# Will this change to a Trainium2 kernel pass its check?

The kernel runs 3 model parts in a row (gemma, jetmoe, whisper) on the 8 cores of one Trainium2 chip. It is written with Tile and Bass and kept as a source tree under src/, which a build step joins into one file. The check builds it, runs it in the instruction-level simulator with the race detector on, and compares the outputs with a reference. The source before the change passes.

## The change

~~~diff
--- a/src/jetmoe/body.py
+++ b/src/jetmoe/body.py
@@ -5,7 +5,7 @@
 from src.common.sync import section, shift_code
 from src.jetmoe.combine import finish_sums, hand_on, send_rows, start_sums
 from src.jetmoe.config import (
-    AHEAD, BATCHES, COMPLETE, DOWN, E, LAST, N_GROUPS, N_PIECES, SEND_BEHIND, SENDS, TB,
+    AHEAD, BATCHES, COMPLETE, DOWN, E, LAST, N_GROUPS, N_PIECES, SEND_BEHIND, SENDS, SHARED_AT, TB,
 )
 from src.jetmoe.dispatch import (
     evacuate_gathered, evacuate_half, evacuate_tile, gather_tile, norm_scales, slot_scales_prepare, sum_squares,
@@ -13,13 +13,12 @@
 )
 from src.jetmoe.down import copy_rows, cut_windows, down_pieces, turn_windows
 from src.jetmoe.overflow import recompute_dense
-from src.jetmoe.plan import LATE
+from src.jetmoe.plan import DOWN_BANKS, LATE
 from src.jetmoe.route import load_slots_in_use, load_window_starts
-from src.jetmoe.routed import (
-    Projection, activate_gate, gate_projection, multiply_up, up_projection_rest, up_projection_start,
-)
+from src.jetmoe.routed import activate_gate, gate_projection, multiply_up, up_projection
 from src.jetmoe.shared import (
-    shared_activate, shared_gather_send, shared_products, shared_rows_exchange, shared_turn, take_shared_rows,
+    shared_activate, shared_down_bank, shared_down_products, shared_gather_send, shared_products, shared_rows_exchange,
+    shared_turn, take_shared_rows,
 )
 LEAP = {DVE: 22, ACT: 160, POOL: 203}
 def preload(k, function):
@@ -34,8 +33,8 @@
         "squares:0 transpose:0 gather:0 take:0",
         "transpose:1 gather:1 half:1:0:act half:1:1:dve squares:1 preload:silu",
         "products:0",
-        """norms:0:2 products:1 activate:0 activate:1 squares:2 transpose:2 gather:2 take:2 norms:2:3 products:2
-        turn:0 turn:1 activate:2""",
+        """norms:0:2 products:1 activate:0 activate:1 squares:2 transpose:2 gather:2 turn:0 turn:1 take:2 norms:2:3
+        products:2 activate:2""",
     )
     play(k, order[step], STAGES)
     if step == TB - 1:
@@ -48,36 +47,37 @@
     k.hidden += shared_gather_send(k, 1)
 def connect_hidden(k):
     k.hidden_tiles()
-    k.ex_hidden = open_exchange(k, [k.hs_all], 6, 0, "b", patient=False)
+    k.ex_hidden = open_exchange(k, [k.hs_all], 6, 1, "b", patient=False)
 def connect(k, following):
     k.received_tiles(following)
     remote = [k.s_recv, *k.y_recv, k.following]
     k.ex = open_exchange(k, remote, SENDS, 1, "a", patient=False)
 def shared_expert(k):
     play(k, "load_slots", STAGES)
-def gate_section(k, p):
+def gate_up_section(k, p):
     nc = k.nc
-    with section(k.tc, "gate") as done:
+    with section(k.tc, "gate_up") as done:
         k.shape_reg = nc.tensor.shape_register(0)
         nc.tensor.move_shape([k.shape_reg], [[(1, k.n_slots)]])
         shared_activate(k, TB - 1, p)
         gate_projection(k, p)
         activate_gate(k, p)
-        used = [k.hsT[-1], k.hs_last, k.sg_last, k.rstd, k.c.ident, k.sg, k.hT, k.rs_wide, k.pick, k.slot_rstd, *k.bank]
-        done(p.tile3, 4, *used, *k.ring.read())
-def up_start_section(k, p):
-    with section(k.tc, "up_start") as done:
-        p.up = Projection(k, p, 1)
-        up_projection_start(k, p)
-        done(p.started, 1, k.hT, *k.bank, *k.ring.read())
-def up_section(k, p):
-    with section(k.tc, "up") as done:
-        up_projection_rest(k, p)
+        up_projection(k, p)
+        multiply_up(k, p)
+        used = [k.hsT[-1], k.hs_last, k.sg_last, k.rstd, k.c.ident, k.rs_wide, k.pick, k.slot_rstd]
+        done(p.tile3, 4, *used, k.hid, *k.bank, *k.ring.read())
+        done(p.upped, N_BANKS, k.sg, k.hT)
+def down_start_section(k, p):
+    with section(k.tc, "down_start") as done:
+        p.down = Reader(k.ring, k.nc.tensor, p, 2 * N_PIECES, len(DOWN), P, spent=p.spent)
+        down_pieces(k, p, range(SHARED_AT))
+        k.nc.tensor.wait_ge(p.upped, N_BANKS)
+        for b in range(TB):
+            shared_down_products(k, p, b)
         take_shared_rows(k, p)
-        multiply_up(k, p)
-        done(p.sent, TB, k.s_send, k.hs_all, k.wsd)
-        done(p.summed, TB, k.hid, k.c.zeros, *k.bank, *k.ring.read())
-        done(p.upped, N_BANKS, k.sg, k.hT)
+        done(p.sent, TB, k.s_send, k.hs_all, k.wsd, *(shared_down_bank(k, b) for b in range(2)))
+        summing = [k.bank[b] for b, (first, _) in enumerate(DOWN_BANKS) if first < DOWN[0][3]]
+        done(p.summed, TB, k.hid, *summing, *k.ring.read())
 def down_section(k, p):
     with section(k.tc, "down") as done:
         for i, groups in enumerate(BATCHES):
@@ -85,8 +85,7 @@
         done(p.rows[N_GROUPS - 1], 2, k.yw, k.c.ident, k.hid, *k.bank)
         for n, i in enumerate(k.ring.last_pieces()):
             done(p.spent, n + 1, k.ring.slots[i % k.ring.n])
-        p.down = Reader(k.ring, k.nc.tensor, p, 2 * N_PIECES, len(DOWN), P, spent=p.spent)
-        down_pieces(k, p, range(0, COMPLETE[0] + 2))
+        down_pieces(k, p, range(SHARED_AT, COMPLETE[0] + 2))
         turn_windows(k, p, 0)
         turn_windows(k, p, 1)
         down_pieces(k, p, range(COMPLETE[0] + 2, len(DOWN)))
@@ -101,13 +100,12 @@
         k.nc.gpsimd.wait_ge(k.ring.freed, SEND_BEHIND)
 def routed_expert(k):
     p = k.p
-    gate_section(k, p)
+    gate_up_section(k, p)
     k.hidden += shared_gather_send(k, 2)
     load_window_starts(k)
-    up_start_section(k, p)
     for arrival in k.hidden:
         k.ex_hidden.arrive(arrival)
-    up_section(k, p)
+    down_start_section(k, p)
     k.free("hs_all")
 def overflow_check(k):
     flag = k.nc.values_load(k.flag[:], min_val=0, max_val=N_CORES * E + E)
@@ -115,6 +113,7 @@
         recompute_dense(k)
 def down_and_sums(k, between):
     shared_rows_exchange(k)
+    k.ex_hidden.settle()
     written = {DVE: k.hid, ACT: k.s_send, POOL: k.rstd}
     shift_code(k.nc, {which: (n, written[which]) for which, n in LEAP.items()})
     down_section(k, k.p)
--- a/src/jetmoe/config.py
+++ b/src/jetmoe/config.py
@@ -21,7 +21,7 @@
 N_PIECES = ND * F // PIECE
 BLOCKS_PER_PIECE = PIECE // P
 RING = 12
-UP_START = 11
+SHARED_AT = 4
 BANKWISE = 3
 GROUPS = ((0, 6), (6, 4), (10, 3), (13, 3))
 N_GROUPS = len(GROUPS)
--- a/src/jetmoe/layer.py
+++ b/src/jetmoe/layer.py
@@ -57,6 +57,6 @@
         return self.tile(name + "_last" * (i == LAST), f"{name}{i}", [P, 2, batch_width(i)])
 class Pipeline(Signals):
     def __init__(self, k):
-        names = ("started", "tile3", "scales", "gated", "silu", "scaled", "upped", "filled", "summed", "taken", "sent", "spent")
+        names = ("tile3", "scales", "gated", "silu", "scaled", "upped", "filled", "summed", "sent", "spent")
         super().__init__(k.sems, *names, **dict.fromkeys(("full", "cut", "turned", "rows"), N_GROUPS))
 
--- a/src/jetmoe/routed.py
+++ b/src/jetmoe/routed.py
@@ -3,10 +3,10 @@
 from src.common.ring import Reader, Sums, spans
 from src.common.sync import in_turn
 from src.jetmoe.config import (
-    BANKWISE, BLOCKS_PER_PIECE, CAP, ND, NF, N_PIECES, PER_BANK, STRIDE, TB, UP_START,
+    BANKWISE, BLOCKS_PER_PIECE, CAP, ND, NF, N_PIECES, PER_BANK, STRIDE, TB,
 )
 from src.jetmoe.dispatch import slot_scales
-from src.jetmoe.shared import shared_down_products, shared_turn
+from src.jetmoe.shared import shared_turn
 def slots_matmul(k, out, lhsT, rhs, first, **how):
     if not first:
         out, rhs = (ap.shape_from_register(k.shape_reg) for ap in (out, rhs))
@@ -23,8 +23,7 @@
             before.pop((j, f), lambda: None)()
             start, last = j == 0 and sums.opens(f), j == ND - 1
             mm = slots_matmul(k, sums[f], piece[:, ts(at, P)], k.hT[:, j, :], j == 0, start=start, stop=last)
-            sems = [p.started] if (self.phase, j, f) == (1, 0, 0) else []
-            self.reader.took(i, mm, *sems, *[p.filled] * (last and sums.completes(f)))
+            self.reader.took(i, mm, *[p.filled] * (last and sums.completes(f)))
         assert not before
 def hidden_sums(k):
     return Sums(k.bank, spans(NF, PER_BANK), CAP, STRIDE)
@@ -42,22 +41,11 @@
     projection.run(rows(3, 5, range(last)))
     wait(p.scales, 2)
     projection.run(rows(3, 5, (last,)) + rows(5, ND, range(NF)))
-def up_projection_start(k, p):
+def up_projection(k, p):
     wait = k.nc.tensor.wait_ge
     freed = {(0, PER_BANK * b): lambda b=b: wait(p.gated, b + 1) for b in range(N_BANKS)}
     order = [(j, f) for first, n in hidden_sums(k).spans for j in range(BANKWISE) for f in range(first, first + n)]
-    p.up.run(order + [(j, f) for j in range(BANKWISE, UP_START) for f in range(NF)], freed)
-def up_projection_rest(k, p):
-    for b in range(TB):
-        j = UP_START + b
-        p.up.run([(j, f) for f in range(NF - 1)])
-        if b:
-            k.nc.tensor.wait_ge(p.sent, b)
-        p.up.run([(j, NF - 1)])
-        shared_down_products(k, p, b)
-    j = UP_START + TB
-    p.up.run([(j, f) for f in range(NF)], {(j, NF - 1): lambda: k.nc.tensor.wait_ge(p.sent, TB)})
-    p.up.run([(j, f) for j in range(UP_START + TB + 1, ND) for f in range(NF)])
+    Projection(k, p, 1).run(order + [(j, f) for j in range(BANKWISE, ND) for f in range(NF)], freed)
 def activate_gate(k, p):
     sums, nc = hidden_sums(k), k.nc
     def scale(dst, src):
--- a/src/jetmoe/shared.py
+++ b/src/jetmoe/shared.py
@@ -45,30 +45,27 @@
     nj, tokens, mine = P // 16, slice(*HIDDEN[n]), k.hsT[n]
     return [
         k.ex_hidden.everyone(
-            k.hs_all[:, js, tokens], src, "R (j i) f -> S (R i) j f", sizes={"j": js.stop - js.start}, tracked=False,
-            later=True,
+            k.hs_all[:, js, tokens], src, "R (j i) f -> S (R i) j f", sizes={"j": js.stop - js.start}, later=True,
         )
         for src, js in ((mine[:, 0, :], slice(0, nj)), (mine[0:FSB, 1, :], slice(nj, FSJ)))
     ]
-def shared_down_place(k):
-    return k.bank[N_BANKS - 1][:, 512 - DSL : 512]
+def shared_down_bank(k, b):
+    return k.bank[N_BANKS - 2 + b % 2]
+def shared_down_place(k, b):
+    return shared_down_bank(k, b)[:, ts(b // 2, DSL)]
 def shared_down_products(k, p, b):
+    if b >= 2:
+        k.nc.tensor.wait_ge(p.sent, b - 1)
     for j in range(FSJ):
         mm = k.nc.tensor.matmul(
-            shared_down_place(k), k.hs_all[:, j, ts(b, P)], k.wsd[:, j, :],
-            start=False, stop=j == FSJ - 1, skip_group_check=True,
+            shared_down_place(k, b), k.hs_all[:, j, ts(b, P)], k.wsd[:, j, :],
+            start=b < 2 and j == 0, stop=j == FSJ - 1, skip_group_check=True,
         )
         p(mm, *[p.summed] * (j == FSJ - 1))
 def take_shared_rows(k, p):
-    nc = k.nc
     for b in range(TB):
-        nc.scalar.wait_ge(p.summed, b + 1)
-        copy = take(nc, ACT, k.s_send[:, b, :], shared_down_place(k))
-        if b < TB - 1:
-            copy.then_inc(p.taken, 1)
-            nc.scalar.wait_ge(p.taken, b + 1)
-            copy = nc.scalar.activation(shared_down_place(k), k.c.zero_columns(DSL), AF.Copy)
-        copy.then_inc(p.sent, 1)
+        k.nc.scalar.wait_ge(p.summed, b + 1)
+        take(k.nc, ACT, k.s_send[:, b, :], shared_down_place(k, b)).then_inc(p.sent, 1)
 def shared_rows_exchange(k):
     rows = k.s_recv[:].rearrange("m (r f) -> m r f", r=N_CORES)
     k.ex.everyone(rows, k.s_send[:], rearrange="R (S i) b f -> S (i b) R f")
~~~

## Review

The diff moves the shared-expert down products to two banks, k.bank[N_BANKS-2] and k.bank[N_BANKS-1], and drops the zeroing copy and p.taken. This look, from the shared.py hunk, asks how the present file names hs_all, the shared_turn place, and the code around shared_gather_send and take_shared_rows.

~~~text
$ cat -n src/jetmoe/shared.py | sed -n '1,80p'
1	from src.common.hw import ACT, AF, ALU, BF16, N_BANKS, N_CORES, P, ts
2	from src.common.products import accumulate, take, transpose_all
3	from src.jetmoe.config import DSL, FSA, FSB, FSJ, FSL, HIDDEN, ND, TB
4	def shared_bank(k, b):
5	    return k.bank[(0, 7)[b % 2]]
6	def shared_products(k, b):
7	    out = shared_bank(k, b)[:, 0 : 2 * FSL].rearrange("p (n f) -> p n f", n=2)
8	    k.products.append(accumulate(k.nc, out, [(k.xT[:, j, ts(b, P)], k.ws[:, :, j, :]) for j in range(ND)]))
9	def shared_activate(k, b, p=None):
10	    nc, bank = k.nc, shared_bank(k, b)
11	    rs = k.rstd[:, b : b + 1]
12	    def by_block(ap):
13	        return ap.rearrange("p (i j) -> p j i", j=FSJ)
14	    sg, hs = (k.sg_s, k.hs[b]) if p is None else (k.sg_last, k.hs_last)
15	    act = nc.scalar.activation(sg[:], bank[:, 0:FSL], AF.Silu, scale=rs)
16	    if p is not None:
17	        act.then_inc(p.tile3, 1)
18	        nc.vector.wait_ge(p.tile3, 1)
19	    mult = nc.vector.scalar_tensor_tensor(
20	        hs[:].rearrange("p (j i) -> p j i", j=FSJ), by_block(bank[:, FSL : 2 * FSL]), rs, by_block(sg[:]),
21	        ALU.mult, ALU.mult,
22	    )
23	    if p is not None:
24	        mult.then_inc(p.tile3, 1)
25	def turned_place(k, b):
26	    bank, at = ((7, 0), (7, 2 * P), (0, 0), (7, 0))[b]
27	    return k.bank[bank][:].bitcast(BF16)[:, at : at + 2 * P]
28	def shared_turn(k, b, p=None):
29	    nc, tb, hs = k.nc, turned_place(k, b), k.hs[b] if p is None else k.hs_last
30	    if p is not None:
31	        nc.tensor.wait_ge(p.tile3, 2)
32	    turn = transpose_all(
33	        nc, k.c.ident[:], [(tb[:, 0:P], hs[:, 0:FSA]), (tb[0:FSB, P : 2 * P], hs[:, FSA:FSL])]
34	    )
35	    if p is not None:
36	        turn.then_inc(p.tile3, 1)
37	        nc.scalar.wait_ge(p.tile3, 3)
38	    n = next(n for n, (_, last) in enumerate(HIDDEN) if b * P < last)
39	    mine, at = k.hsT[n], slice(b * P - HIDDEN[n][0], (b + 1) * P - HIDDEN[n][0])
40	    take(nc, ACT, mine[:, 0, at], tb[:, 0:P])
41	    copy = take(nc, ACT, mine[0:FSB, 1, at], tb[0:FSB, P : 2 * P])
42	    if p is not None:
43	        copy.then_inc(p.tile3, 1)
44	def shared_gather_send(k, n):
45	    nj, tokens, mine = P // 16, slice(*HIDDEN[n]), k.hsT[n]
46	    return [
47	        k.ex_hidden.everyone(
48	            k.hs_all[:, js, tokens], src, "R (j i) f -> S (R i) j f", sizes={"j": js.stop - js.start}, tracked=False,
49	            later=True,
50	        )
51	        for src, js in ((mine[:, 0, :], slice(0, nj)), (mine[0:FSB, 1, :], slice(nj, FSJ)))
52	    ]
53	def shared_down_place(k):
54	    return k.bank[N_BANKS - 1][:, 512 - DSL : 512]
55	def shared_down_products(k, p, b):
56	    for j in range(FSJ):
57	        mm = k.nc.tensor.matmul(
58	            shared_down_place(k), k.hs_all[:, j, ts(b, P)], k.wsd[:, j, :],
59	            start=False, stop=j == FSJ - 1, skip_group_check=True,
60	        )
61	        p(mm, *[p.summed] * (j == FSJ - 1))
62	def take_shared_rows(k, p):
63	    nc = k.nc
64	    for b in range(TB):
65	        nc.scalar.wait_ge(p.summed, b + 1)
66	        copy = take(nc, ACT, k.s_send[:, b, :], shared_down_place(k))
67	        if b < TB - 1:
68	            copy.then_inc(p.taken, 1)
69	            nc.scalar.wait_ge(p.taken, b + 1)
70	            copy = nc.scalar.activation(shared_down_place(k), k.c.zero_columns(DSL), AF.Copy)
71	        copy.then_inc(p.sent, 1)
72	def shared_rows_exchange(k):
73	    rows = k.s_recv[:].rearrange("m (r f) -> m r f", r=N_CORES)
74	    k.ex.everyone(rows, k.s_send[:], rearrange="R (S i) b f -> S (i b) R f")
~~~

Present lines show shared tiles turn through banks 7 and 0 (line 26), products sit in banks 0 or 7 (line 5), and hs_all gathers are tracked=False now. The diff's body.py hunk moves turn:0 and turn:1 ahead of take:2 and products:2. This look asks what the whole step order and the sections are.

~~~text
$ cat -n src/jetmoe/body.py | sed -n '22,101p'
22	    shared_activate, shared_gather_send, shared_products, shared_rows_exchange, shared_turn, take_shared_rows,
23	)
24	LEAP = {DVE: 22, ACT: 160, POOL: 203}
25	def preload(k, function):
26	    k.nc.scalar.preload_act_table(dict(silu=AF.Silu)[function])
27	STAGES = dict(
28	    preload=preload, squares=sum_squares, transpose=transpose_tile, gather=gather_tile, take=evacuate_tile, half=evacuate_half,
29	    norms=norm_scales, prepare_scales=slot_scales_prepare, gathered=evacuate_gathered,
30	    products=shared_products, activate=shared_activate, turn=shared_turn, load_slots=load_slots_in_use,
31	)
32	def early_tiles(k, step):
33	    order = (
34	        "squares:0 transpose:0 gather:0 take:0",
35	        "transpose:1 gather:1 half:1:0:act half:1:1:dve squares:1 preload:silu",
36	        "products:0",
37	        """norms:0:2 products:1 activate:0 activate:1 squares:2 transpose:2 gather:2 take:2 norms:2:3 products:2
38	        turn:0 turn:1 activate:2""",
39	    )
40	    play(k, order[step], STAGES)
41	    if step == TB - 1:
42	        k.hidden = shared_gather_send(k, 0)
43	def last_tile(k):
44	    order = """
45	        squares:3 transpose:3 gather:3 half:3:0:dve norms:3:4 half:3:1:dve turn:2 products:3 gathered prepare_scales
46	    """
47	    play(k, order, STAGES)
48	    k.hidden += shared_gather_send(k, 1)
49	def connect_hidden(k):
50	    k.hidden_tiles()
51	    k.ex_hidden = open_exchange(k, [k.hs_all], 6, 0, "b", patient=False)
52	def connect(k, following):
53	    k.received_tiles(following)
54	    remote = [k.s_recv, *k.y_recv, k.following]
55	    k.ex = open_exchange(k, remote, SENDS, 1, "a", patient=False)
56	def shared_expert(k):
57	    play(k, "load_slots", STAGES)
58	def gate_section(k, p):
59	    nc = k.nc
60	    with section(k.tc, "gate") as done:
61	        k.shape_reg = nc.tensor.shape_register(0)
62	        nc.tensor.move_shape([k.shape_reg], [[(1, k.n_slots)]])
63	        shared_activate(k, TB - 1, p)
64	        gate_projection(k, p)
65	        activate_gate(k, p)
66	        used = [k.hsT[-1], k.hs_last, k.sg_last, k.rstd, k.c.ident, k.sg, k.hT, k.rs_wide, k.pick, k.slot_rstd, *k.bank]
67	        done(p.tile3, 4, *used, *k.ring.read())
68	def up_start_section(k, p):
69	    with section(k.tc, "up_start") as done:
70	        p.up = Projection(k, p, 1)
71	        up_projection_start(k, p)
72	        done(p.started, 1, k.hT, *k.bank, *k.ring.read())
73	def up_section(k, p):
74	    with section(k.tc, "up") as done:
75	        up_projection_rest(k, p)
76	        take_shared_rows(k, p)
77	        multiply_up(k, p)
78	        done(p.sent, TB, k.s_send, k.hs_all, k.wsd)
79	        done(p.summed, TB, k.hid, k.c.zeros, *k.bank, *k.ring.read())
80	        done(p.upped, N_BANKS, k.sg, k.hT)
81	def down_section(k, p):
82	    with section(k.tc, "down") as done:
83	        for i, groups in enumerate(BATCHES):
84	            done(p.rows[groups[-1]], 2, k.y_send[i])
85	        done(p.rows[N_GROUPS - 1], 2, k.yw, k.c.ident, k.hid, *k.bank)
86	        for n, i in enumerate(k.ring.last_pieces()):
87	            done(p.spent, n + 1, k.ring.slots[i % k.ring.n])
88	        p.down = Reader(k.ring, k.nc.tensor, p, 2 * N_PIECES, len(DOWN), P, spent=p.spent)
89	        down_pieces(k, p, range(0, COMPLETE[0] + 2))
90	        turn_windows(k, p, 0)
91	        turn_windows(k, p, 1)
92	        down_pieces(k, p, range(COMPLETE[0] + 2, len(DOWN)))
93	        turn_windows(k, p, 2)
94	        turn_windows(k, p, 3)
95	        for which in (DVE, ACT):
96	            for groups in ((0, 1), (2, 3)):
97	                for g in groups:
98	                    cut_windows(k, p, g, which)
99	                for g in groups:
100	                    copy_rows(k, p, g, which)
101	        k.nc.gpsimd.wait_ge(k.ring.freed, SEND_BEHIND)
~~~

Lines 58-80 of body.py gave the sections: the gate section listed the banks under tile3 at 4, and the up section listed sg and hT under upped at N_BANKS. The diff's down_start section calls down_pieces before its own wait on upped. This look, from the section and open_exchange names, asks where both, down_pieces, multiply_up and DOWN_BANKS are defined.

~~~text
$ grep -rnE 'def (section|open_exchange|down_pieces|multiply_up|everyone|settle|arrive|play|take|in_turn|shift_code)\b|DOWN_BANKS|DOWN\b|SHARED_AT|class (Reader|Sums|Signals|Ring|Exchange)|everyone\(|arrive\(|settle\(|HIDDEN\b' src
src/jetmoe/down.py:5:from src.jetmoe.config import CAP, COMPLETE, DOWN, GROUPS, NF, N_GROUPS, PER_BANK, STRIDE, WIN, in_batch
src/jetmoe/down.py:6:from src.jetmoe.plan import CUT_BANKS, DOWN_BANKS, TURN_BANKS
src/jetmoe/down.py:9:    return Sums(k.bank, DOWN_BANKS, CAP, STRIDE)
src/jetmoe/down.py:11:    _, rows, col, cols = DOWN[n]
src/jetmoe/down.py:15:def down_pieces(k, p, pieces):
src/jetmoe/down.py:18:        row, _, col, cols = DOWN[n]
src/jetmoe/down.py:34:    at, n = DOWN_BANKS[b]
src/jetmoe/body.py:8:    AHEAD, BATCHES, COMPLETE, DOWN, E, LAST, N_GROUPS, N_PIECES, SEND_BEHIND, SENDS, TB,
src/jetmoe/body.py:88:        p.down = Reader(k.ring, k.nc.tensor, p, 2 * N_PIECES, len(DOWN), P, spent=p.spent)
src/jetmoe/body.py:92:        down_pieces(k, p, range(COMPLETE[0] + 2, len(DOWN)))
src/jetmoe/body.py:109:        k.ex_hidden.arrive(arrival)
src/jetmoe/body.py:136:    k.ex.settle()
src/jetmoe/body.py:139:    k.ex.arrive(k.rows[i])
src/jetmoe/config.py:31:DOWN = [(r, 2, 0, 10) for r in range(0, 22, 2)] + [(r, min(5, 22 - r), 10, 6) for r in range(0, 22, 5)]
src/jetmoe/config.py:35:HIDDEN = ((0, 2 * P), (2 * P, 3 * P), (3 * P, T))
src/jetmoe/layer.py:6:    BATCHES, CAP, D, DSL, FSJ, FSL, HIDDEN, IN_SBUF, LAST, ND, NF, N_GROUPS, OWN, PIECE, RING, T, TB, batch_width,
src/jetmoe/layer.py:29:        self.hsT = [self.tile("hsT", f"hsT{n}", [P, 2, last - first]) for n, (first, last) in enumerate(HIDDEN)]
src/jetmoe/shared.py:3:from src.jetmoe.config import DSL, FSA, FSB, FSJ, FSL, HIDDEN, ND, TB
src/jetmoe/shared.py:38:    n = next(n for n, (_, last) in enumerate(HIDDEN) if b * P < last)
src/jetmoe/shared.py:39:    mine, at = k.hsT[n], slice(b * P - HIDDEN[n][0], (b + 1) * P - HIDDEN[n][0])
src/jetmoe/shared.py:45:    nj, tokens, mine = P // 16, slice(*HIDDEN[n]), k.hsT[n]
src/jetmoe/shared.py:47:        k.ex_hidden.everyone(
src/jetmoe/shared.py:74:    k.ex.everyone(rows, k.s_send[:], rearrange="R (S i) b f -> S (i b) R f")
src/jetmoe/plan.py:42:DOWN_BANKS = ((0, 3), (3, 3), (6, 2), (8, 2), (10, 3), (13, 3))
src/jetmoe/routed.py:72:def multiply_up(k, p):
src/jetmoe/loads.py:6:from src.jetmoe.config import DOWN, DSL, E, FSJ, FSL, ND, N_PIECES, OWN, PIECE, ROWS, TB
src/jetmoe/loads.py:31:    return pieces + [Piece(v[:, r : r + nr, c * P : (c + nc) * P], (nr, nc * P)) for r, nr, c, nc in DOWN]
src/whisper/body.py:33:    k.bg.settle()
src/whisper/body.py:118:    k.ex.settle()
src/whisper/columns.py:56:    k.ex.everyone(
src/whisper/self_attn.py:90:    k.ex.everyone(k.MC[:], k.mixC[:], "R (s q) t -> S (R s) q t", sizes=dict(s=16, q=2))
src/schedule.py:38:        gemma.ex_out.settle()
src/gemma/body.py:76:    k.ex.settle()
src/gemma/oproj.py:48:    k.ex.everyone(k.h_main[t][:].rearrange("p (R j) q -> p R j q", j=2), a[:], "R p j q -> S p R j q")
src/common/sync.py:16:def section(tc, name, after=None):
src/common/sync.py:29:def shift_code(nc, nops):
src/common/sync.py:37:def in_turn(completed, jobs, first=0):
src/common/sync.py:41:class Signals:
src/common/products.py:14:def take(nc, which, dst, src):
src/common/stream.py:18:    def section(self, name, loads, after=None, in_flight=lambda i: SLOTS):
(59 lines in all)
~~~

plan.py line 42 maps down sums over banks 0 to 5, config.py line 31 gives the first eleven pieces columns 0 to 9, and sync.py line 16 holds section. The hazard is down pieces reading hid and overwriting up sums before upped. This look asks which waits down_pieces itself performs.

~~~text
$ cat -n src/jetmoe/down.py | sed -n '1,70p'
1	import concourse.bass as bass
2	from src.common.hw import ACT, BF16, DVE, N_CORES, P, engine, ts
3	from src.common.products import take
4	from src.common.ring import Sums
5	from src.jetmoe.config import CAP, COMPLETE, DOWN, GROUPS, NF, N_GROUPS, PER_BANK, STRIDE, WIN, in_batch
6	from src.jetmoe.plan import CUT_BANKS, DOWN_BANKS, TURN_BANKS
7	from src.jetmoe.routed import slots_matmul
8	def down_sums(k):
9	    return Sums(k.bank, DOWN_BANKS, CAP, STRIDE)
10	def down_order(n):
11	    _, rows, col, cols = DOWN[n]
12	    groups = [GROUPS[g] for g in range(N_GROUPS) if COMPLETE[g] == n]
13	    spans = [range(first - col, first - col + count) for first, count in groups] or [range(cols)]
14	    return [(a, c) for span in spans for a in range(rows) for c in span]
15	def down_pieces(k, p, pieces):
16	    seen, sums = 0, down_sums(k)
17	    for n in pieces:
18	        row, _, col, cols = DOWN[n]
19	        piece = p.down.piece(n)
20	        ends = {sum(GROUPS[g]) - 1: p.full[g] for g in range(N_GROUPS) if COMPLETE[g] == n}
21	        for a, c in down_order(n):
22	            fb, blk = row + a, col + c
23	            need = max(sums.find(blk)[0], fb // PER_BANK) + 1
24	            if n <= COMPLETE[0] and need > seen:
25	                k.nc.tensor.wait_ge(p.upped, need)
26	                seen = need
27	            w, start, last = piece[:, ts(a * cols + c, P)], fb == 0 and sums.opens(blk), fb == NF - 1
28	            mm = slots_matmul(k, sums[blk], w, k.hid[:, fb, :], fb == 0, start=start, stop=last)
29	            p.down.took(n, mm, *([ends[blk]] if last and blk in ends else ()))
30	def cut_windows(k, p, g, which):
31	    if which not in CUT_BANKS[g]:
32	        return
33	    b, sums = CUT_BANKS[g][which], down_sums(k)
34	    at, n = DOWN_BANKS[b]
35	    engine(k.nc, which).wait_ge(p.full[g], 1)
36	    for c in range(N_CORES):
37	        src = sums.all_of(b)[:, :, bass.ds(k.start_of[c], WIN)].rearrange("p a (u r) -> p a u r", u=2)
38	        last = take(k.nc, which, k.yw[:, at : at + n, :, c, :], src)
39	    last.then_inc(p.cut[g], 1)
40	def turn_windows(k, p, g):
41	    nc = k.nc
42	    first, n = GROUPS[g]
43	    nc.tensor.wait_ge(p.cut[g], len(CUT_BANKS[g]))
44	    if g and TURN_BANKS[g] == TURN_BANKS[g - 1]:
45	        nc.tensor.wait_ge(p.rows[g - 1], 2)
46	    for u, b in enumerate(TURN_BANKS[g]):
47	        tb = k.bank[b][:].bitcast(BF16)
48	        for a in range(n):
49	            mm = nc.tensor.transpose(tb[:, ts(a, P)], k.yw[:, first + a, u].rearrange("p s r -> p (s r)"), k.c.ident[:])
50	            p(mm, *[p.turned[g]] * (a == n - 1))
51	def copy_rows(k, p, g, which):
52	    _, n = GROUPS[g]
53	    u = (DVE, ACT).index(which)
54	    engine(k.nc, which).wait_ge(p.turned[g], u + 1)
55	    i, at = in_batch(g)
56	    src, dst = k.bank[TURN_BANKS[g][u]][:].bitcast(BF16)[:, 0 : n * P], k.y_send[i][:, u, at : at + n * P]
57	    take(k.nc, which, dst, src).then_inc(p.rows[g], 1)
~~~

The same grep placed multiply_up at routed.py line 72, while the diff merges gate and up into one section. This look, from that line, asks in which order hid and the up banks are written and read, and which signal each step increments.

~~~text
$ cat -n src/jetmoe/routed.py | sed -n '8,84p'
8	from src.jetmoe.dispatch import slot_scales
9	from src.jetmoe.shared import shared_down_products, shared_turn
10	def slots_matmul(k, out, lhsT, rhs, first, **how):
11	    if not first:
12	        out, rhs = (ap.shape_from_register(k.shape_reg) for ap in (out, rhs))
13	    return k.nc.tensor.matmul(out, lhsT, rhs, skip_group_check=True, **how)
14	class Projection:
15	    def __init__(self, k, p, phase):
16	        self.k, self.p, self.phase, self.sums = k, p, phase, hidden_sums(k)
17	        self.reader = Reader(k.ring, k.nc.tensor, p, phase * N_PIECES, N_PIECES, P)
18	    def run(self, order, before=()):
19	        k, p, sums, before = self.k, self.p, self.sums, dict(before)
20	        for j, f in order:
21	            i, at = divmod(j * NF + f, BLOCKS_PER_PIECE)
22	            piece = self.reader.piece(i)
23	            before.pop((j, f), lambda: None)()
24	            start, last = j == 0 and sums.opens(f), j == ND - 1
25	            mm = slots_matmul(k, sums[f], piece[:, ts(at, P)], k.hT[:, j, :], j == 0, start=start, stop=last)
26	            sems = [p.started] if (self.phase, j, f) == (1, 0, 0) else []
27	            self.reader.took(i, mm, *sems, *[p.filled] * (last and sums.completes(f)))
28	        assert not before
29	def hidden_sums(k):
30	    return Sums(k.bank, spans(NF, PER_BANK), CAP, STRIDE)
31	def gate_projection(k, p):
32	    last, wait = NF - 1, k.nc.tensor.wait_ge
33	    projection = Projection(k, p, 0)
34	    def rows(first, end, blocks):
35	        return [(j, f) for j in range(first, end) for f in blocks]
36	    projection.run(rows(0, 2, range(last)))
37	    shared_turn(k, TB - 1, p)
38	    projection.run(rows(2, 3, range(last)))
39	    wait(p.tile3, 4)
40	    projection.run(rows(0, 3, (last,)))
41	    slot_scales(k, p, k.bank[N_BANKS - 1][:, STRIDE : STRIDE + CAP])
42	    projection.run(rows(3, 5, range(last)))
43	    wait(p.scales, 2)
44	    projection.run(rows(3, 5, (last,)) + rows(5, ND, range(NF)))
45	def up_projection_start(k, p):
46	    wait = k.nc.tensor.wait_ge
47	    freed = {(0, PER_BANK * b): lambda b=b: wait(p.gated, b + 1) for b in range(N_BANKS)}
48	    order = [(j, f) for first, n in hidden_sums(k).spans for j in range(BANKWISE) for f in range(first, first + n)]
49	    p.up.run(order + [(j, f) for j in range(BANKWISE, UP_START) for f in range(NF)], freed)
50	def up_projection_rest(k, p):
51	    for b in range(TB):
52	        j = UP_START + b
53	        p.up.run([(j, f) for f in range(NF - 1)])
54	        if b:
55	            k.nc.tensor.wait_ge(p.sent, b)
56	        p.up.run([(j, NF - 1)])
57	        shared_down_products(k, p, b)
58	    j = UP_START + TB
59	    p.up.run([(j, f) for f in range(NF)], {(j, NF - 1): lambda: k.nc.tensor.wait_ge(p.sent, TB)})
60	    p.up.run([(j, f) for j in range(UP_START + TB + 1, ND) for f in range(NF)])
61	def activate_gate(k, p):
62	    sums, nc = hidden_sums(k), k.nc
63	    def scale(dst, src):
64	        by_slot = k.slot_rstd[:].rearrange("p (a s) -> p a s", a=1).to_broadcast(list(dst.shape))
65	        return lambda: combine(nc, dst, src, by_slot, ALU.mult)
66	    def silu(values):
67	        return lambda: nc.scalar.activation(values, values, AF.Silu)
68	    gates = [k.sg[:, first : first + n, :] for first, n in sums.spans]
69	    in_turn(p.filled, [(nc.vector, scale(gate, sums.all_of(b)), p.gated) for b, gate in enumerate(gates)])
70	    in_turn(p.gated, [(nc.scalar, silu(gate), p.silu) for gate in gates])
71	    in_turn(p.silu, [(nc.vector, scale(gate, gate), p.scaled) for gate in gates])
72	def multiply_up(k, p):
73	    sums = hidden_sums(k)
74	    k.nc.vector.wait_ge(p.scaled, N_BANKS)
75	    def multiply(b, first, n):
76	        blocks = slice(first, first + n)
77	        return lambda: combine(k.nc, k.hid[:, blocks, :], sums.all_of(b), k.sg[:, blocks, :], ALU.mult)
78	    in_turn(p.filled, [(k.nc.vector, multiply(b, *span), p.upped) for b, span in enumerate(sums.spans)], N_BANKS)
~~~

down.py lines 23-26 wait on upped for both the source hid bank and the destination bank, and routed.py lines 72-78 increment upped per bank after filled. down_pieces for range(SHARED_AT) restarts seen at 0. Open: tile release and merged done calls. What do section, Signals and in_turn do?

~~~text
$ cat -n src/common/sync.py | sed -n '1,75p'
1	from contextlib import contextmanager
2	from concourse import mybir
3	from src.common.hw import SP, engine
4	class Semaphores:
5	    def __init__(self, tc):
6	        self.tc, self.held = tc, {}
7	    def get(self, name):
8	        if name not in self.held:
9	            self.held[name] = self.tc.alloc_semaphore(name)
10	        return self.held[name]
11	    def ring(self, name, n):
12	        return [self.get(f"{name}{i}") for i in range(n)]
13	    def engines(self, *names):
14	        return [self.get(f"by_{name}") for name in names]
15	@contextmanager
16	def section(tc, name, after=None):
17	    listed = {}
18	    def done(sem, value, *tiles):
19	        listed.setdefault((sem, value), []).extend(tile[:] for tile in tiles)
20	    with tc.tile_critical(name=name, done=listed) as inner:
21	        if after is not None:
22	            start_after(tc, inner, after)
23	        yield done
24	def start_after(tc, instruction, earlier, reason="(no reason given)"):
25	    info = mybir.DependencyInfo(mybir.DependencyClass.Sync, mybir.DependencyReason.DATA)
26	    tc.add_manual_dep(instruction, earlier.ins.name, info, reason=reason)
27	def no_wait(tc, later, earlier, reason):
28	    tc.declare_no_dep(later.ins, earlier.ins, reason=reason)
29	def shift_code(nc, nops):
30	    for which, (n, tile) in nops.items():
31	        waiter = engine(nc, which)
32	        for _ in range(n):
33	            waiter.keepalive_nop([waiter.lower_ap(tile[:])])
34	def look_back(nc, *spent, on=SP):
35	    waiter = engine(nc, on)
36	    waiter.keepalive_nop([waiter.lower_ap(tile[:]) for tile in spent])
37	def in_turn(completed, jobs, first=0):
38	    for n, (on, issue, sem) in enumerate(jobs):
39	        on.wait_ge(completed, first + n + 1)
40	        issue().then_inc(sem, 1)
41	class Signals:
42	    def __init__(self, sems, *names, **rings):
43	        self.owed = []
44	        for name in names:
45	            setattr(self, name, sems.get(name))
46	        for name, n in rings.items():
47	            setattr(self, name, sems.ring(name, n))
48	    def __call__(self, instruction, *sems):
49	        queue = [*self.owed, *sems]
50	        if queue:
51	            instruction.then_inc(queue[0], 1)
52	        self.owed = queue[1:]
~~~

The line-41 Signals class attaches increments to instructions and section takes the done lists, but the fourth argument of open_exchange changes from 0 to 1 in connect_hidden and a settle is added. This look, from those names in the diff, asks where open_exchange and its methods live and how each caller uses the fourth argument.

~~~text
$ grep -rnE 'open_exchange|def (everyone|settle|arrive|exchange)|tracked|later=|hs_all|hidden_tiles|hsT|ring\.read|def (read|last_pieces|took|piece|zero_columns)|spent' src
src/jetmoe/body.py:1:from src.common.exchange import open_exchange
src/jetmoe/body.py:50:    k.hidden_tiles()
src/jetmoe/body.py:51:    k.ex_hidden = open_exchange(k, [k.hs_all], 6, 0, "b", patient=False)
src/jetmoe/body.py:55:    k.ex = open_exchange(k, remote, SENDS, 1, "a", patient=False)
src/jetmoe/body.py:66:        used = [k.hsT[-1], k.hs_last, k.sg_last, k.rstd, k.c.ident, k.sg, k.hT, k.rs_wide, k.pick, k.slot_rstd, *k.bank]
src/jetmoe/body.py:67:        done(p.tile3, 4, *used, *k.ring.read())
src/jetmoe/body.py:72:        done(p.started, 1, k.hT, *k.bank, *k.ring.read())
src/jetmoe/body.py:78:        done(p.sent, TB, k.s_send, k.hs_all, k.wsd)
src/jetmoe/body.py:79:        done(p.summed, TB, k.hid, k.c.zeros, *k.bank, *k.ring.read())
src/jetmoe/body.py:87:            done(p.spent, n + 1, k.ring.slots[i % k.ring.n])
src/jetmoe/body.py:88:        p.down = Reader(k.ring, k.nc.tensor, p, 2 * N_PIECES, len(DOWN), P, spent=p.spent)
src/jetmoe/body.py:111:    k.free("hs_all")
src/jetmoe/body.py:124:    k.ex_root = open_exchange(k, k.finished, len(BATCHES), 0, "c")
src/jetmoe/layer.py:28:    def hidden_tiles(self):
src/jetmoe/layer.py:29:        self.hsT = [self.tile("hsT", f"hsT{n}", [P, 2, last - first]) for n, (first, last) in enumerate(HIDDEN)]
src/jetmoe/layer.py:30:        self.hs_all = self.tile("hs_all", "hs_all", [P, FSJ, T])
src/jetmoe/layer.py:60:        names = ("started", "tile3", "scales", "gated", "silu", "scaled", "upped", "filled", "summed", "taken", "sent", "spent")
src/jetmoe/shared.py:39:    mine, at = k.hsT[n], slice(b * P - HIDDEN[n][0], (b + 1) * P - HIDDEN[n][0])
src/jetmoe/shared.py:45:    nj, tokens, mine = P // 16, slice(*HIDDEN[n]), k.hsT[n]
src/jetmoe/shared.py:48:            k.hs_all[:, js, tokens], src, "R (j i) f -> S (R i) j f", sizes={"j": js.stop - js.start}, tracked=False,
src/jetmoe/shared.py:49:            later=True,
src/jetmoe/shared.py:58:            shared_down_place(k), k.hs_all[:, j, ts(b, P)], k.wsd[:, j, :],
src/jetmoe/plan.py:11:    hsT=area("D1", 16384, 2048),
src/jetmoe/plan.py:13:    hs_all=area("F", 0, 11264),
src/jetmoe/routed.py:10:def slots_matmul(k, out, lhsT, rhs, first, **how):
src/jetmoe/routed.py:13:    return k.nc.tensor.matmul(out, lhsT, rhs, skip_group_check=True, **how)
src/jetmoe/combine.py:8:    return k.ex.scatter_rows(k.y_recv[i][:], k.y_send[i][:], later=True)
src/whisper/cross_attn.py:62:        nc.tensor.matmul(k.oT[0:64, :], lhsT=v[0], rhs=k.PT[:, kt, 0:T], **fl)
src/whisper/cross_attn.py:63:        nc.tensor.matmul(k.oT[64:128, :], lhsT=v[1], rhs=k.PT[:, kt, T : 2 * T], **fl)
src/whisper/cross_attn.py:64:        nc.tensor.matmul(k.oC[:, :], lhsT=v[2], rhs=k.PT[:, kt, 2 * T : 240], **fl)
src/whisper/body.py:1:from src.common.exchange import open_exchange
src/whisper/body.py:32:def settle_units(k):
src/whisper/body.py:48:    k.ex = open_exchange(k, received, SENDS, 1, "b", patient=False)
src/whisper/cross_kv.py:41:                    ps[64 * b : 64 * b + 64, :], lhsT=k.w_ck[a // 5][:, a % 5, 128:192],
src/whisper/cross_kv.py:80:def reads(name):
src/whisper/mlp.py:73:            dn[b][:, j - lo, :], lhsT=k.w_down[:, m, j::NK], rhs=k.hid[:, m, :], start=m == 0 and j == lo,
src/whisper/mlp.py:93:def exchange_partials(k):
src/whisper/mlp.py:98:        k.nc.tensor.matmul(ps[:, j::NK], lhsT=k.Y3[:, T * j : T * j + T], rhs=k.every16[:], start=True, stop=True)
src/whisper/columns.py:33:        nc.tensor.matmul(yps[m][:], lhsT=w[:, m::2], rhs=act, start=n == 0, stop=n == len(tiles) - 1)
src/whisper/columns.py:44:        nc.tensor.matmul(gr[:, 0:T], lhsT=raw[:, m, :], rhs=raw[:, m, :], start=m == 0, **fl)
(70 lines in all)
~~~

sync.py lines 16-23 show section passes each listed semaphore and value to tile_critical. The grep named src/common/exchange as the source of open_exchange. The moved turn:0 and turn:1 write bank 7 (line 26 of shared.py) between gather:2 and take:2. Which banks do gather and take use?

~~~text
$ cat -n src/jetmoe/dispatch.py | sed -n '1,78p'
1	from src.common.hw import ACT, ALU, BF16, DVE, F32, P, ts
2	from src.common.norms import power, square_sum
3	from src.common.products import accumulate, take, take_blocks, take_scaled, transpose_all
4	from src.common.ring import Sums, spans
5	from src.common.vectors import feature_blocks, split_high_low
6	from src.jetmoe.config import CAP, D, EPS, ND, PER_BANK, STRIDE, TB
7	def sum_squares(k, b):
8	    junk = k.hT[:].rearrange("p j s -> p (j s)")[:, 0:D]
9	    square_sum(k.nc, k.x[b], k.ssq[:, b : b + 1], junk)
10	def norm_scales(k, first, end):
11	    tiles = slice(first, end)
12	    k.nc.vector.tensor_scalar(
13	        out=k.ssq[:, tiles], in0=k.ssq[:, tiles], scalar1=1.0 / D, scalar2=EPS, op0=ALU.mult, op1=ALU.add
14	    )
15	    power(k.nc, k.rstd[:, tiles], k.ssq[:, tiles], k.c.minus_half[:].to_broadcast([P, end - first]))
16	def half_bank(k, h):
17	    return k.bank[(0, 7)[h]][:].bitcast(BF16).rearrange("p (j t) -> p j t", j=ND // 2)
18	def transpose_tile(k, b):
19	    x = feature_blocks(k.x[b], ND)
20	    transpose_all(k.nc, k.c.ident[:], [(half_bank(k, j // 8)[:, j % 8, :], x[:, j, :]) for j in range(ND)])
21	def evacuate_tile(k, b):
22	    for h in range(2):
23	        evacuate_half(k, b, h, "dve")
24	def evacuate_half(k, b, h, who):
25	    js, which = ts(h, ND // 2), dict(act=ACT, dve=DVE)[who]
26	    take_blocks(k.nc, which, k.xT[:, js, ts(b, P)], half_bank(k, h), k.gT[:, js], wide=which == DVE)
27	def gathered(k):
28	    return Sums(k.bank[1:], spans(ND + 2, PER_BANK), CAP, STRIDE)
29	def spare_columns(k):
30	    return gathered(k)[ND + 1]
31	def gather_tile(k, b):
32	    sums, x = gathered(k), feature_blocks(k.x[b], ND)
33	    for j in range(ND):
34	        k.picked = k.nc.tensor.matmul(
35	            sums[j], x[:, j, :], k.pick[:, b, :],
36	            start=b == 0 and sums.opens(j), stop=b == TB - 1, skip_group_check=True,
37	        )
38	def slot_scales_prepare(k):
39	    terms = [k.small(name, [P, TB]) for name in ("rs_hi", "rs_lo")]
40	    split_high_low(k.nc, [term[:] for term in terms], k.rstd[:])
41	    k.rs_wide = k.small("rs_wide", [P, 2, TB, P])
42	    for n, term in enumerate(terms):
43	        take(k.nc, DVE, k.rs_wide[:, n], term[:].rearrange("p (b o) -> p b o", o=1).to_broadcast([P, TB, P]))
44	    k.slot_rstd = k.small("slot_rstd", [P, CAP], F32)
45	def slot_scales(k, p, out):
46	    pairs = [(k.rs_wide[:, n // TB, n % TB, :], k.pick[:, n % TB, :]) for n in range(2 * TB)]
47	    accumulate(k.nc, out, pairs, start=False, skip_group_check=True).then_inc(p.scales, 1)
48	    k.nc.vector.wait_ge(p.scales, 1)
49	    take(k.nc, DVE, k.slot_rstd[:], out).then_inc(p.scales, 1)
50	def evacuate_gathered(k):
51	    sums = gathered(k)
52	    for j in range(ND):
53	        which = (DVE, ACT)[sums.find(j)[0] % 2]
54	        take_scaled(k.nc, which, k.hT[:, j, :], sums[j], k.gT[:, j : j + 1])
~~~

dispatch.py lines 16-26 put the second half of transpose:2 in bank 7 and read it in take:2, so turn:0 and turn:1 (bf16 columns 0 to 511) would overwrite it: hazard open to firing. Still open: the down Reader now starts in an earlier section. Which pieces and counts do the ring's read, took, last_pieces and Reader use?

~~~text
$ cat -n src/common/ring.py | sed -n '1,80p'
1	from math import prod
2	from typing import NamedTuple
3	from src.common.sync import section
4	class Piece(NamedTuple):
5	    src: object
6	    shape: tuple
7	class Ring:
8	    def __init__(self, program, n, pieces):
9	        self.tc, self.nc, sems = program.tc, program.nc, program.sems
10	        self.fed, self.freed, self.issued = sems.ring("fed", n), sems.get("freed"), sems.get("issued")
11	        self.n, self.pieces, self.slots = n, list(pieces), {}
12	        self.used = {}
13	    def feed(self, name, numbers, after=None):
14	        sync = self.nc.sync
15	        with section(self.tc, name, after) as done:
16	            done(self.issued, 1, *(self.slots[slot] for slot in sorted({i % self.n for i in numbers})))
17	            sync.sem_inc(self.issued, 1)
18	            for i in numbers:
19	                if i >= self.n:
20	                    sync.wait_ge(self.freed, i - self.n + 1)
21	                src, shape = self.pieces[i]
22	                sync.dma_start(out=self._place(i, shape), in_=src).then_inc(self.fed[i % self.n], 16)
23	    def _place(self, i, shape):
24	        dst = self.slots[i % self.n][:, 0 : prod(shape)]
25	        return dst.rearrange("p (a d) -> p a d", a=shape[0]) if len(shape) == 2 else dst
26	    def wait(self, engine, i):
27	        engine.wait_ge(self.fed[i % self.n], 16 * (i // self.n + 1))
28	    def piece(self, i):
29	        self.used[i % self.n] = self.slots[i % self.n]
30	        return self.slots[i % self.n]
31	    def read(self):
32	        used, self.used = list(self.used.values()), {}
33	        return used
34	    def has_later(self, i):
35	        return i + self.n < len(self.pieces)
36	    def last_pieces(self):
37	        return [i for i in range(len(self.pieces)) if not self.has_later(i)]
38	class Sums:
39	    def __init__(self, banks, spans, width, stride):
40	        self.banks, self.spans, self.width, self.stride = banks, spans, width, stride
41	    def find(self, n):
42	        return next((b, n - first) for b, (first, count) in enumerate(self.spans) if first <= n < first + count)
43	    def opens(self, n):
44	        return self.find(n)[1] == 0
45	    def completes(self, n):
46	        b, place = self.find(n)
47	        return place == self.spans[b][1] - 1
48	    def __getitem__(self, n):
49	        b, place = self.find(n)
50	        return self.banks[b][:, place * self.stride : place * self.stride + self.width]
51	    def all_of(self, b):
52	        columns = self.banks[b][:, 0 : self.spans[b][1] * self.stride]
53	        return columns.rearrange("p (a s) -> p a s", s=self.stride)[:, :, 0 : self.width]
54	def spans(count, per_bank):
55	    return [(first, min(per_bank, count - first)) for first in range(0, count, per_bank)]
56	class Reader:
57	    def __init__(self, ring, engine, signal, first, pieces, block, spent=None):
58	        self.ring, self.engine, self.signal, self.first, self.spent = ring, engine, signal, first, spent
59	        self.left = [prod(ring.pieces[first + n].shape) // block for n in range(pieces)]
60	        self.waited = 0
61	    def piece(self, n):
62	        while self.waited <= n:
63	            self.ring.wait(self.engine, self.first + self.waited)
64	            self.waited += 1
65	        return self.ring.piece(self.first + n)
66	    def took(self, n, instruction, *sems):
67	        self.left[n] -= 1
68	        if self.left[n] == 0:
69	            sems = [*sems, self.ring.freed]
70	            if self.spent is not None and not self.ring.has_later(self.first + n):
71	                sems.append(self.spent)
72	        self.signal(instruction, *sems)
~~~

ring.py lines 33-37 and 66-72 give spent to the final ring.n pieces; with RING 12 and 16 down pieces from config.py line 31 that begins at piece 4, equal to SHARED_AT, so spent stays in down. Still open: ex_hidden became tracked, with fourth argument 1 and a settle. What do those do?

~~~text
$ cat -n src/common/exchange.py | sed -n '1,80p'
1	from concourse.kernels.custom_comms import collective
2	from src.common.hw import ALL, ALU, N_CORES, POOL
3	from src.common.topology import arms, increments_to_root
4	RING = 34
5	def open_exchange(k, outs, sends, lanes, stream, patient=True):
6	    program = k.program
7	    n = sends + lanes if program.exchanges else RING
8	    assert sends + lanes <= RING
9	    program.exchanges += 1
10	    block = k.tc.collective(replica_groups=ALL, shared_outs=[o[:] for o in outs], sems=n, stream=stream)
11	    return Exchange(k.tc, block, n - sends - lanes, sends, patient)
12	class Exchange:
13	    def __init__(self, tc, block, spare, sends, patient):
14	        self.tc, self.block, self.patient = tc, block, patient
15	        self.cc = block.__enter__()
16	        slots = list(self.cc.sems)[spare:]
17	        self.arrivals, self.lanes = slots[:sends], slots[sends:]
18	        self.unread = []
19	    def _begin(self, tracked):
20	        lane = None
21	        if tracked:
22	            lane = self.lanes.pop(0)
23	            self.lanes.append(lane)
24	            while self.patient and any(u[0] is lane for u in self.unread):
25	                self._settle_oldest()
26	        return self.arrivals.pop(0), lane
27	    def _sent(self, lane=None, count=0, srcs=()):
28	        if lane is not None:
29	            self.unread.append((lane, count, list(srcs)))
30	        if self.block is not None:
31	            self.block.__exit__(None, None, None)
32	            self.block = None
33	    def meet(self, *outs):
34	        self.cc.wait_entry_barrier(synchronizes=[o[:] for o in outs])
35	        self._sent()
36	    def everyone(self, dst, src, repeat=None, tracked=True, later=False, **pattern):
37	        arrived, lane = self._begin(tracked)
38	        if repeat is not None:
39	            pattern["repeat"] = repeat
40	        inc = self.cc.remote_dma_broadcast_einops(dst, src, remote_sem=arrived, local_sem=lane, **pattern)
41	        self._sent(lane, self.tc.nc.gpsimd.remote_dma_broadcast_local_sem_inc, [src])
42	        if later:
43	            return arrived, inc, dst
44	        self.arrive((arrived, inc, dst))
45	    def gather(self, dst, src):
46	        self.everyone(dst, src, _pattern("R p -> S p R", src))
47	    def gather_rows(self, dst, src):
48	        self.everyone(dst, src, _pattern("R p -> S (R p)", src))
49	    def gather_in_turn(self, dst, src):
50	        self.everyone(dst, src, _pattern("R i -> S (i R)", src))
51	    def scatter(self, dst, src, **how):
52	        return self.everyone(dst, src, rearrange=_pattern("R (S i) -> S i R", src), **how)
53	    def scatter_rows(self, dst, src, **how):
54	        sizes = dict(i=src.shape[0] // N_CORES)
55	        return self.everyone(dst, src, rearrange=_pattern("R (S i) -> S (R i)", src), sizes=sizes, **how)
56	    def scatter_blocks(self, dst, src, **how):
57	        i, blocks = src.shape[0] // N_CORES, src.rearrange("p (c f) -> p c f", c=N_CORES)
58	        return self.everyone(dst, blocks, rearrange="R (S i) c f -> S (c i) R f", sizes=dict(i=i), **how)
59	    def arrive(self, arrival):
60	        slot, inc, dst = arrival
61	        self.cc.wait_inc(slot, inc, acquire=[dst])
62	    def pair(self, moves, beside=()):
63	        arrived, lane = self._begin(True)
64	        share = 16 // len(moves(0))
65	        for core in arms(self.tc, [POOL]):
66	            self.cc.remote_dma_fused(
67	                [
68	                    core.transfer(core.rank ^ flip, range(n * share, (n + 1) * share), pieces, arrived)
69	                    for n, (flip, pieces) in enumerate(moves(core.rank % 2))
70	                ],
71	                local_sem=lane,
72	            )
73	            for issue in beside:
74	                issue(core)
75	        every = [piece for parity in range(2) for _, pieces in moves(parity) for piece in pieces]
76	        self._sent(lane, 16, [src for _, src in every])
77	        self.cc.wait_inc(arrived, 16, acquire=[dst for dst, _ in every])
78	    def to_root(self, parts, everyone=False):
79	        self.in_arms(self.sends_to_root(parts, everyone))
80	        self._sent()
~~~

exchange.py lines 19-44 and 59-61: a tracked send needs one lane semaphore, records its source as unread, and arrive passes the send's own arrival semaphore to cc.wait_inc, so the six sends have separate arrival counts, while with one lane they share its semaphore; the bodies of settle lay below line 80. Still open: ring feeds and the position of settle. What order do the lines of body.py from line 102 on give?

~~~text
$ cat -n src/jetmoe/body.py | sed -n '102,161p'
102	def routed_expert(k):
103	    p = k.p
104	    gate_section(k, p)
105	    k.hidden += shared_gather_send(k, 2)
106	    load_window_starts(k)
107	    up_start_section(k, p)
108	    for arrival in k.hidden:
109	        k.ex_hidden.arrive(arrival)
110	    up_section(k, p)
111	    k.free("hs_all")
112	def overflow_check(k):
113	    flag = k.nc.values_load(k.flag[:], min_val=0, max_val=N_CORES * E + E)
114	    with k.tc.If(flag > 0):
115	        recompute_dense(k)
116	def down_and_sums(k, between):
117	    shared_rows_exchange(k)
118	    written = {DVE: k.hid, ACT: k.s_send, POOL: k.rstd}
119	    shift_code(k.nc, {which: (n, written[which]) for which, n in LEAP.items()})
120	    down_section(k, k.p)
121	    k.free(*(f"slot{i}" for i in range(k.ring.n)))
122	    k.finished_tiles()
123	    k.rows = {i: send_rows(k, i) for i in AHEAD}
124	    k.ex_root = open_exchange(k, k.finished, len(BATCHES), 0, "c")
125	    for i in AHEAD:
126	        for g in BATCHES[i]:
127	            start_sums(k, g)
128	        finish_batch(k, i)
129	        hand_on(k, i)
130	    k.handed = k.copied
131	    between()
132	    for g in BATCHES[LAST]:
133	        start_sums(k, g)
134	    k.rows[LAST] = send_rows(k, LAST)
135	    k.ex_root.meet(*k.finished)
136	    k.ex.settle()
137	    overflow_check(k)
138	def finish_batch(k, i):
139	    k.ex.arrive(k.rows[i])
140	    for g in BATCHES[i]:
141	        finish_sums(k, g)
142	def finish_last(k):
143	    finish_batch(k, LAST)
144	    k.map.let_go()
145	    k.free(*LATE)
~~~

The diff puts the new settle after shared_rows_exchange (body.py line 117) and ahead of down_section (line 120), while feeds do not appear there. Still open: the order of ring feeds against down_start, and whether play keeps the order of its words. Which lines call feed, define play and accumulate, and place the stages?

~~~text
$ grep -rnE 'feed\(|def play|early_tiles|last_tile|connect_hidden|routed_expert\(|down_and_sums\(|def (accumulate|transpose_all)|\.split\(|FSL|^DSL|^PER_BANK|^STRIDE|^COMPLETE|^D,|^FS|start=' src
src/jetmoe/dispatch.py:36:            start=b == 0 and sums.opens(j), stop=b == TB - 1, skip_group_check=True,
src/jetmoe/dispatch.py:47:    accumulate(k.nc, out, pairs, start=False, skip_group_check=True).then_inc(p.scales, 1)
src/jetmoe/down.py:28:            mm = slots_matmul(k, sums[blk], w, k.hid[:, fb, :], fb == 0, start=start, stop=last)
src/jetmoe/body.py:32:def early_tiles(k, step):
src/jetmoe/body.py:43:def last_tile(k):
src/jetmoe/body.py:49:def connect_hidden(k):
src/jetmoe/body.py:102:def routed_expert(k):
src/jetmoe/body.py:116:def down_and_sums(k, between):
src/jetmoe/config.py:9:FS = 1408
src/jetmoe/config.py:10:FSL = FS // N_CORES
src/jetmoe/config.py:11:FSA, FSB = P, FSL - P
src/jetmoe/config.py:17:STRIDE = 170
src/jetmoe/config.py:18:PER_BANK = 3
src/jetmoe/config.py:32:COMPLETE = (10, 10, 15, 15)
src/jetmoe/config.py:34:FSJ = FSL // 16
src/jetmoe/config.py:36:DSL = D // N_CORES
src/jetmoe/layer.py:6:    BATCHES, CAP, D, DSL, FSJ, FSL, HIDDEN, IN_SBUF, LAST, ND, NF, N_GROUPS, OWN, PIECE, RING, T, TB, batch_width,
src/jetmoe/layer.py:26:        self.sg_s = self.small("sg_s", [P, FSL], F32)
src/jetmoe/layer.py:27:        self.hs = [self.tile(region, f"hs{b}", [P, FSL]) for b, region in enumerate(("small", "small", "more"))]
src/jetmoe/layer.py:37:        self.hs_last = tile("last", "hs_last", [P, FSL])
src/jetmoe/layer.py:38:        self.sg_last = tile("last", "sg_last", [P, FSL], F32)
src/jetmoe/shared.py:3:from src.jetmoe.config import DSL, FSA, FSB, FSJ, FSL, HIDDEN, ND, TB
src/jetmoe/shared.py:7:    out = shared_bank(k, b)[:, 0 : 2 * FSL].rearrange("p (n f) -> p n f", n=2)
src/jetmoe/shared.py:15:    act = nc.scalar.activation(sg[:], bank[:, 0:FSL], AF.Silu, scale=rs)
src/jetmoe/shared.py:20:        hs[:].rearrange("p (j i) -> p j i", j=FSJ), by_block(bank[:, FSL : 2 * FSL]), rs, by_block(sg[:]),
src/jetmoe/shared.py:33:        nc, k.c.ident[:], [(tb[:, 0:P], hs[:, 0:FSA]), (tb[0:FSB, P : 2 * P], hs[:, FSA:FSL])]
src/jetmoe/shared.py:59:            start=False, stop=j == FSJ - 1, skip_group_check=True,
src/jetmoe/routed.py:25:            mm = slots_matmul(k, sums[f], piece[:, ts(at, P)], k.hT[:, j, :], j == 0, start=start, stop=last)
src/jetmoe/loads.py:6:from src.jetmoe.config import DOWN, DSL, E, FSJ, FSL, ND, N_PIECES, OWN, PIECE, ROWS, TB
src/jetmoe/loads.py:19:    k.ws, half = k.tile("ws", "ws", [P, 2, ND, FSL]), ND // 2
src/jetmoe/combine.py:26:        accumulate(k.nc, ob, pairs, start=False, skip_group_check=True)
src/whisper/cross_attn.py:57:        fl = dict(start=first and n == 0, stop=last and n == len(tiles) - 1)
src/whisper/body.py:23:def play_units(k, order):
src/whisper/cross_kv.py:24:        return accumulate(k.nc, cell["ps"][:], pairs, start=half == 0, stop=half == 1)
src/whisper/cross_kv.py:42:                    rhs=k.memT[:, a, frames(f + b)], start=a == 0, stop=a == NK - 1,
src/whisper/cross_kv.py:54:        return accumulate(k.nc, cell["ps"][:], pairs, start=half == 0, stop=half == 1)
src/whisper/mlp.py:73:            dn[b][:, j - lo, :], lhsT=k.w_down[:, m, j::NK], rhs=k.hid[:, m, :], start=m == 0 and j == lo,
src/whisper/mlp.py:98:        k.nc.tensor.matmul(ps[:, j::NK], lhsT=k.Y3[:, T * j : T * j + T], rhs=k.every16[:], start=True, stop=True)
src/whisper/columns.py:33:        nc.tensor.matmul(yps[m][:], lhsT=w[:, m::2], rhs=act, start=n == 0, stop=n == len(tiles) - 1)
src/whisper/columns.py:44:        nc.tensor.matmul(gr[:, 0:T], lhsT=raw[:, m, :], rhs=raw[:, m, :], start=m == 0, **fl)
(73 lines in all)
~~~

The last grep gave config sizes (STRIDE 170, PER_BANK 3, COMPLETE (10, 10, 15, 15)) but its printed 40 of 73 lines showed neither feed calls nor play, so feed order and the word order of play stay open. What the PSUM start flag does for rows 2 and 3 is also unread. Does the overwrite of bank 7 before take:2 decide the check?

## Verdict

1. The change moves turn:0 and turn:1 ahead of take:2 (body.py 37-38), joins gate with up, and moves shared-expert down products into down_start.
2. dispatch.py 16-20: transpose:2 writes blocks 8 to 15 into bank 7 as bf16. Lines 21-26: take:2 copies them to xT. Before, take:2 stood ahead of both turns.
3. shared.py 25-33: turn:0 writes bank 7 from bf16 column 0 and turn:1 from column 2*P, two blocks each: [P, P] and [FSB, P]. These cover blocks 8 and 10 fully, and 9 and 11 in FSB partitions. Now they precede take:2, which copies hidden values into xT; products:2 (shared.py 8) uses them. Dependencies in program order would only preserve this wrong order. It fires if play keeps word order, which was not read.
4. Down pieces: down.py 23-26 waits upped for source and destination banks; routed.py 72-78 increments it. Closed.
5. Shared banks 6 and 7 lie outside DOWN_BANKS 0 to 5 (plan.py 42); the diff waits upped, then sent before rows 2 and 3. Overlap closed; start-flag behaviour open, likely harmless.
6. spent: ring.py 33-37 and 66-72 make pieces 4 to 15 the last twelve. Closed.
7. Exchange: arrivals have separate semaphores, and one lane serves tracked sends (exchange.py 19-44). The settle body and feed order are open, likely sound.
8. Step 3 weighs most: the build likely succeeds and outputs differ.

Forecast: wrong values.

## The check

~~~text
tile_stack_gemma_jetmoe_whisper_b.py: 50 modules, 3218 lines
Relative error of output 0 in the simulator: 8.000e-03
Relative error of output 1 in the simulator: 9.647e-02
Relative error of output 2 in the simulator: 1.020e-02
E   AssertionError: relative error 9.646510e-02 > 2e-2 in output 1
E   assert 0.09646510000351868 < 0.02
1 failed
~~~

## Finding the cause

The run ended in a relative error of 9.646510e-02 on output 1 with no race or deadlock in the lines printed, as the step order forecast. Still unread is whether play keeps the order of its words. This look asks where play is defined and how it splits an order.

~~~text
$ grep -rnE 'def play|play\(|\bplay\b' src
src/jetmoe/body.py:3:from src.common.order import play
src/jetmoe/body.py:39:    play(k, order[step], STAGES)
src/jetmoe/body.py:46:    play(k, order, STAGES)
src/jetmoe/body.py:56:    play(k, "load_slots", STAGES)
src/whisper/body.py:3:from src.common.order import play
src/whisper/body.py:23:def play_units(k, order):
src/whisper/body.py:24:    play(k, order, STAGES, background=k.bg)
src/gemma/body.py:3:from src.common.order import play, run
src/gemma/body.py:48:    play(k, "x:0 stats:0 warm:4:4 xx:1 stats:1 scale:0", STAGES)
src/gemma/body.py:57:    play(k, order, STAGES, steps)
src/gemma/body.py:63:    play(k, order, STAGES, k.steps)
src/gemma/body.py:71:    play(k, order, STAGES, steps)
src/gemma/body.py:75:    play(k, "u3 s2* u2* u3 s3 u3 s3* u3*", STAGES, steps)
src/common/order.py:9:def play(k, order, stages, steps=(), background=None):
~~~

The grep placed play at src/common/order.py line 9 and did not show its body. This look asks whether lines 1 to 40 issue the stages in the order of the words.

~~~text
$ cat -n src/common/order.py | sed -n '1,40p'
1	def run(steps, count=None):
2	    while count is None or count > 0:
3	        try:
4	            next(steps)
5	        except StopIteration:
6	            return
7	        if count is not None:
8	            count -= 1
9	def play(k, order, stages, steps=(), background=None):
10	    for word in order.split():
11	        name, *args = word.rstrip("*-").split(":")
12	        if name in steps:
13	            run(steps[name], None if word.endswith("*") else 1)
14	        elif background is not None and name in background.units:
15	            background.unit(name, load=not word.endswith("-"))
16	        else:
17	            stages[name](k, *(int(arg) if arg.isdigit() else arg for arg in args))
18	class Background:
19	    def __init__(self, stream, units, reads):
20	        self.stream, self.units, self.reads = stream, units, reads
21	        self.evacuate, self.pending, self.last = None, None, None
22	        self.loads, self.rate = [], 1
23	    def unit(self, name, load=True):
24	        assert self.pending not in self.reads(name), (self.pending, name)
25	        last, evacuate = self.units.pop(name)()
26	        self.settle()
27	        self.evacuate, self.pending, self.last = evacuate, name, last or self.last
28	        if self.loads and load:
29	            self.stream.behind(self.loads[: self.rate], self.last)
30	            del self.loads[: self.rate]
31	    def settle(self):
32	        if self.evacuate:
33	            self.evacuate()
34	        self.evacuate, self.pending = None, None
~~~

order.py lines 10-17 issue each stage in the order of its word, so turn:0 and turn:1 are issued before take:2. Still open is whether stop=True on rows 0 and 1 alters what start=False does for rows 2 and 3 in the same bank. Which lines in docs describe start, stop and accumulation?

~~~text
$ grep -rnE 'start=|pending.zero|zero.?region|accumulation group|skip_group_check' docs
(library or docs, not printed)
~~~

docs/trainium-docs/memories/02-psum.md says that start=True clears the write bits of the whole bank in the 32-partition quadrants that the matmul writes, that a later start=False matmul overwrites where the bit is clear, and that stop leaves the bits; rows 2 and 3 are therefore sound, since each lands in columns not written since row 0 or 1 opened its bank. Does putting take:2 ahead of turn:0 restore output 1?

The check names output 1, relative error 9.646510e-02 against 2e-2. In body.py, early_tiles now plays "gather:2 turn:0 turn:1 take:2"; play (order.py 10-17) issues stages in that order. transpose:2 writes blocks 8 to 15 of token tile 2 into bank 7 as bf16 (dispatch.py 16-20). turn:0 then writes bf16 columns 0 to 255 of the same bank and turn:1 columns 256 to 511 (turned_place and shared_turn in shared.py), the second block of each on FSB partitions. take:2 (dispatch.py 21-26) afterwards copies these hidden values into xT as blocks 8 to 11. products:2 multiplies them, so the shared expert is wrong for tile 2. Before, take:2 preceded both turns; the changed order string set it off.

~~~diff
--- a/src/jetmoe/body.py
+++ b/src/jetmoe/body.py
@@ -33,7 +33,7 @@
         "squares:0 transpose:0 gather:0 take:0",
         "transpose:1 gather:1 half:1:0:act half:1:1:dve squares:1 preload:silu",
         "products:0",
-        """norms:0:2 products:1 activate:0 activate:1 squares:2 transpose:2 gather:2 turn:0 turn:1 take:2 norms:2:3
+        """norms:0:2 products:1 activate:0 activate:1 squares:2 transpose:2 gather:2 take:2 turn:0 turn:1 norms:2:3
         products:2 activate:2""",
     )
     play(k, order[step], STAGES)
~~~

Output 1 likely falls back below 2e-2, with outputs 0 and 2 unchanged near 8.0e-03 and 1.0e-02, and the check likely passes. The turns still precede products:2, and the merged sections stay as the change made them.

~~~text
tile_stack_gemma_jetmoe_whisper_b.py: 50 modules, 3218 lines
Relative error of output 0 in the simulator: 8.000e-03
Relative error of output 1 in the simulator: 9.048e-03
Relative error of output 2 in the simulator: 1.020e-02
1 passed
~~~

## Why

In src/jetmoe/body.py the changed order string of early_tiles played turn:0 and turn:1 between transpose:2 and take:2. transpose:2 puts blocks 8 to 15 of token tile 2 in k.bank[7] (half_bank, src/jetmoe/dispatch.py). The two turns write into the columns of blocks 8 to 11 of that bank (turned_place, src/jetmoe/shared.py), so take:2 brought hidden values into k.xT, which products:2 reads. The changed kernel gave a relative error of 9.647e-02 on output 1; moving only take:2 back ahead of both turns gave 9.048e-03 and a pass. The runs do not separate the share of turn:0 from that of turn:1. To carry away: output 1 failed with both turns between transpose:2 and take:2 in bank 7, and held with take:2 ahead of them.

Read before the verdict: src/jetmoe/shared.py:1-80, src/jetmoe/body.py:22-101, src/jetmoe/down.py:1-70, src/jetmoe/routed.py:8-84, src/common/sync.py:1-75, src/jetmoe/dispatch.py:1-78, src/common/ring.py:1-80, src/common/exchange.py:1-80, src/jetmoe/body.py:102-161.
